# Will this change to a Trainium2 kernel pass its check?

The kernel runs 4 model parts in a row (lintf, samvit, mingru, tinystar) on the 8 cores of one Trainium2 chip. It is written with Tile and Bass and kept as a source tree under src/, which a build step joins into one file. The check builds it, runs it in the instruction-level simulator with the race detector on, and compares the outputs with a reference. The source before the change passes.

## The change

~~~diff
--- a/src/common/stream.py
+++ b/src/common/stream.py
@@ -1,6 +1,6 @@
 from dataclasses import dataclass
 from concourse import mybir
-RING = 3
+RING = 6
 MB = 1 << 20
 @dataclass
 class Piece:
--- a/src/schedule.py
+++ b/src/schedule.py
@@ -31,16 +31,12 @@
 }
 FEEDS = {
     "lintf.load": 2.4,
-    "lintf.scatter": 0.3,
-    "lintf.gather": 2.9,
-    "lintf.mlp2": 1.2,
-    "samvit.norm": 4.0,
-    "samvit.swap2": 2.0,
-    "samvit.swap3": 3.0,
-    "samvit.mlp2": 1.2,
-    "mingru.gather": 2.0,
-    "mingru.scatter": 1.0,
-    "mingru.swap": 1.0,
+    "lintf.scatter": 0.5,
+    "lintf.gather": 3.2,
+    "lintf.mlp2": 1.5,
+    "samvit.norm": 5.0,
+    "samvit.swap2": 2.4,
+    "samvit.swap3": 4.5,
 }
 JOBS = {
     "rest": lintf_stages.rest,
@@ -60,11 +56,11 @@
     "samvit.swap2": [("rest", 1), ("y0", 2)],
     "samvit.swap3": [("rest", 1)],
     "samvit.mlp0": [("rest", 1), ("mingru", 2)],
-    "mingru.gather": [("rest_mlp", 3)],
-    "mingru.scatter": [("rest_mlp", 1)],
-    "mingru.mlp0": [("rest_mlp", 1), ("keys", 1), ("tinystar", 2)],
-    "mingru.mlp2": [("keys", 1)],
-    "tinystar.route": [("keys", 4), ("y0", 2)],
+    "mingru.gather": [("rest_mlp", 4), ("keys", 1)],
+    "mingru.scatter": [("rest_mlp", 1), ("keys", 2)],
+    "mingru.mlp0": [("keys", 1), ("tinystar", 2)],
+    "mingru.mlp2": [("keys", 2)],
+    "tinystar.route": [("y0", 2)],
     "tinystar.gather": [("y1", 2), ("y2", 2)],
 }
 ORDERED = {mybir.EngineType.PE, mybir.EngineType.Activation, mybir.EngineType.DVE, mybir.EngineType.Pool, mybir.EngineType.SP}
~~~

## Review

The change raises RING in src/common/stream.py from 3 to 6 and changes FEEDS and the places of the rest_mlp and keys jobs in src/schedule.py. This read opens src/common/stream.py: what does RING size, and which waits or slots depend on it?

~~~text
$ cat -n src/common/stream.py | sed -n '1,80p'
1	from dataclasses import dataclass
2	from concourse import mybir
3	RING = 3
4	MB = 1 << 20
5	@dataclass
6	class Piece:
7	    slot: str
8	    cut: tuple
9	    src: object
10	    @property
11	    def mb(self):
12	        n = 2 / MB
13	        for d in self.src.shape:
14	            n *= d
15	        return n
16	def matrix(env, slot, name, step=1, parts=1):
17	    view = env.ins[name].rearrange("(k p) n -> p k n", p=128)
18	    k, n = view.shape[1:]
19	    ends = [(i, min(i + step, k)) for i in range(0, k, step)]
20	    cols = [slice(i * n // parts, (i + 1) * n // parts) for i in range(parts)]
21	    return [Piece(slot, (slice(None), slice(a, b), c), view[:, a:b, c]) for a, b in ends for c in cols]
22	class Stream:
23	    def __init__(self, tc, nc):
24	        self.tc, self.nc = tc, nc
25	        self.sems = [tc.alloc_semaphore(f"stream{i}") for i in range(RING)]
26	        self.count, self.gate, self.queue, self.allowance = 0, None, [], 0.0
27	    def add(self, pieces):
28	        self.queue += pieces
29	    def hold(self, inst):
30	        self.gate = inst
31	    def feed(self, env, mb):
32	        self.allowance += mb
33	        group = []
34	        while self.queue and self.queue[0].mb <= self.allowance + 1e-9:
35	            piece = self.queue.pop(0)
36	            self.allowance -= piece.mb
37	            if group and group[0].slot != piece.slot:
38	                self.issue(env[group[0].slot], group)
39	                group = []
40	            group.append(piece)
41	        if group:
42	            self.issue(env[group[0].slot], group)
43	    def issue(self, tile, pieces):
44	        turns = [(self.count + i) % RING for i in range(len(pieces))]
45	        self.count += len(pieces)
46	        done, used = {(self.sems[t], 16 * turns.count(t)): [tile] for t in set(turns)}, [0] * RING
47	        with self.tc.tile_critical(name=f"load{self.count}", done=done):
48	            section = self.tc.active_crit_inst
49	            for t, piece in zip(turns, pieces):
50	                if used[t]:
51	                    self.nc.sync.wait_ge(self.sems[t], 16 * used[t])
52	                used[t] += 1
53	                self.nc.sync.dma_start(tile[piece.cut], piece.src).then_inc(self.sems[t], 16)
54	        if self.gate is not None:
55	            info = mybir.DependencyInfo(mybir.DependencyClass.Sync, mybir.DependencyReason.DATA)
56	            self.tc.add_manual_dep(section, self.gate.ins.name, info, reason="the exchange goes first")
57	            self.gate = None
~~~

RING sets the number of stream semaphores (line 25), and issue at lines 43 to 53 deals pieces over them in turn, waiting on SP when a turn repeats in a group. This read opens src/schedule.py below the changed tables: how are FEEDS and the job table turned into order, and is anything left queued checked?

~~~text
$ cat -n src/schedule.py | sed -n '78,150p'
78	def run(env):
79	    for weights in (lintf_load.weights, samvit_load.weights, mingru_load.weights, tinystar_load.weights):
80	        env.stream.add(weights(env))
81	    env.feeds = FEEDS
82	    env.beside = Beside({name: job(env) for name, job in JOBS.items()}, PLACES)
83	    with env.tc.manual_schedule(engines=ORDERED):
84	        for name, step in STEPS:
85	            for early in AHEAD.get(name, ()):
86	                early(env)
87	            step(env)
88	        env.beside.finish()
89	    assert not env.stream.queue
90	    lintf_stages.store(env)
91	    samvit_stages.store(env)
92	    mingru_stages.store(env)
93	    tinystar_stages.store(env)
~~~

Line 89 asserts an empty stream queue, and lines 82 to 88 place jobs through Beside. Open hazards: leftover weights, slots loaded early over live tiles, jobs before their inputs. This lists the files of src: which modules are there for each part?

~~~text
$ wc -l src/*
    1 src/NAME
  206 src/build.py
   19 src/common/acts.py
   62 src/common/arena.py
   35 src/common/banks.py
   18 src/common/consts.py
   26 src/common/env.py
   68 src/common/exchange.py
   33 src/common/matmuls.py
   39 src/common/mlp.py
   54 src/common/norms.py
   22 src/common/ordering.py
   38 src/common/outputs.py
   38 src/common/pair_mlp.py
   10 src/common/project.py
   57 src/common/stream.py
   39 src/common/vectors.py
   13 src/lintf/config.py
   15 src/lintf/load.py
   30 src/lintf/mix.py
   11 src/lintf/mlp.py
   22 src/lintf/norm.py
   44 src/lintf/plan.py
   51 src/lintf/stages.py
   36 src/lintf/state.py
   20 src/main.py
   16 src/mingru/config.py
    8 src/mingru/load.py
   22 src/mingru/mlp.py
   19 src/mingru/norm.py
   28 src/mingru/plan.py
   29 src/mingru/scan.py
   38 src/mingru/stages.py
   42 src/samvit/attend.py
   16 src/samvit/config.py
   35 src/samvit/load.py
   12 src/samvit/mlp.py
   13 src/samvit/norm.py
   36 src/samvit/plan.py
   11 src/samvit/project.py
   25 src/samvit/qkv.py
   29 src/samvit/stages.py
   93 src/schedule.py
   62 src/tinystar/attend.py
   14 src/tinystar/cache.py
   18 src/tinystar/config.py
   15 src/tinystar/load.py
   23 src/tinystar/mlp.py
   19 src/tinystar/norm.py
   45 src/tinystar/plan.py
   32 src/tinystar/qkv.py
   25 src/tinystar/stages.py
 1732 total
~~~

The list names a plan.py for each part. A load fed before a slot's first stage may lie on a live tile, so the later weights matter most. In src/mingru/plan.py, which stage intervals do the weight slots carry?

~~~text
$ cat -n src/mingru/plan.py | sed -n '1,28p'
1	from src.common.arena import F32, Slot
2	from src.common.norms import scratch
3	from src.mingru.config import BLOCKS, CH, D, HID, HT, KT, MLP, N, OUT, SENT, TIME, VEC
4	def slots():
5	    a, pre, scan, end = "lintf.load", "samvit.norm", "mingru.scan", "mingru.mlp"
6	    out = VEC.slots(a, end) + OUT.slots(end, "tinystar.total") + scratch("mingru.n", KT, SENT, "mingru.norm", end, Slot)
7	    out += VEC.wide_slots("samvit.mlp", end, SENT, "mingru_g_a", "mingru_g_m")
8	    out += MLP.slots(a, end, end) + [Slot(f"mingru.w_{w}", (128, KT, CH), a, scan) for w in "yuf"]
9	    out += [Slot(f"mingru.{t}", (CH, TIME), scan, scan, F32) for t in ("gate", "keep", "drop", "feed", "trail", "side")]
10	    out += [
11	        Slot("mingru.w_o", (128, 8, D), pre, "mingru.project"),
12	        Slot("mingru.w_mgate", (128, KT, HID), pre, end),
13	        Slot("mingru.w_mup", (128, KT, HID), pre, end),
14	        Slot("mingru.w_mdown", (128, HT, D), pre, end),
15	        Slot("mingru.b_o", (KT, 128), a, "mingru.project"),
16	        Slot("mingru.f_bias", (128, 1), "samvit.mlp", scan, F32),
17	        Slot("mingru.hT", (128, KT, SENT), "mingru.norm", scan),
18	        Slot("mingru.h", (128, BLOCKS, KT * SENT), a, scan),
19	        Slot("mingru.yr", (128, SENT, KT), "mingru.norm", scan),
20	        Slot("mingru.xr", (128, N, KT), a, "mingru.project"),
21	        Slot("mingru.prod", (CH, 8, N), scan, scan),
22	        Slot("mingru.trails", (CH, 8, N), a, "mingru.project"),
23	        Slot("mingru.x1", (128, KT, N), "mingru.project", end, F32),
24	        Slot("mingru.act", (128, HT, N), end, end, F32),
25	        Slot("mingru.y", (128, KT, N), end, "tinystar.total"),
26	    ]
27	    return out
28	LANDINGS = ["mingru.h", "mingru.xr", "mingru.trails"] + MLP.landings
~~~

The mingru plan gave four weight slots that open only at samvit.norm. The last weights in the queue matter as well. In src/tinystar/plan.py, which stage intervals do the weight slots and the key tiles carry?

~~~text
$ cat -n src/tinystar/plan.py | sed -n '1,45p'
1	from src.common.arena import F32, Slot
2	from src.common.norms import scratch
3	from src.tinystar.config import BLOCKS, D, E, GROUP, HEADS, HID, HT, KEYS, KT, N, OUT, PAIRS, RUN, SEQS, VEC
4	def slots():
5	    a, pre, late, att, end = "lintf.load", "samvit.qkv", "samvit.attend", "tinystar.attend", "tinystar.total"
6	    out = VEC.slots(a, end) + OUT.slots(end, end) + scratch("tinystar.n", KT, N, "tinystar.norm", "tinystar.mlp", Slot)
7	    out += VEC.wide_slots("mingru.mlp", end, N, *VEC.rows)
8	    out += [
9	        Slot("tinystar.k", (RUN, N, BLOCKS, E), pre, "mingru.mlp"),
10	        Slot("tinystar.v", (RUN + 1, N, BLOCKS, E), pre, att),
11	        Slot("tinystar.kT", (128, PAIRS, KEYS + 7), "mingru.norm", att),
12	        Slot("tinystar.w_q", (128, KT, D), late, "tinystar.qkv"),
13	        Slot("tinystar.w_k", (128, KT, E), late, "tinystar.qkv"),
14	        Slot("tinystar.w_v", (128, KT, E), late, "tinystar.qkv"),
15	        Slot("tinystar.w_o", (128, KT, D), late, "tinystar.project"),
16	        Slot("tinystar.w_up", (128, KT, HID), late, "tinystar.mlp"),
17	        Slot("tinystar.w_down", (128, HT, D), late, "tinystar.mlp"),
18	        Slot("tinystar.b_q", (KT, 128), a, "tinystar.qkv"),
19	        Slot("tinystar.b_k", (1, E), a, "tinystar.qkv"),
20	        Slot("tinystar.v_bias", (1, E), a, "tinystar.qkv"),
21	        Slot("tinystar.b_o", (KT, 128), a, "tinystar.project"),
22	        Slot("tinystar.b_up", (HT, 128), a, "tinystar.mlp"),
23	        Slot("tinystar.b_down", (KT, 128), a, end),
24	        Slot("tinystar.yr", (128, 40, 4), "tinystar.norm", "tinystar.norm"),
25	        Slot("tinystar.x", (128, N, 4), a, "tinystar.project"),
26	        Slot("tinystar.h", (128, KT, N), "tinystar.norm", "tinystar.mlp"),
27	        Slot("tinystar.q", (128, PAIRS, GROUP), "mingru.norm", att),
28	        Slot("tinystar.v_new", (N, E), "tinystar.qkv", att),
29	        Slot("tinystar.top", (128, 8), att, att, F32),
30	        Slot("tinystar.p0", (128, KEYS + 7), att, att),
31	        Slot("tinystar.p1", (2 * GROUP, KEYS + 7), att, att),
32	        Slot("tinystar.pT0", (RUN + 1, BLOCKS, 128), pre, att),
33	        Slot("tinystar.pT1", (RUN + 1, BLOCKS, 2 * GROUP), pre, att),
34	        Slot("tinystar.mix_odd", (E, N, HEADS), att, att, F32),
35	        Slot("tinystar.mixT", (128, KT, N), att, "tinystar.project"),
36	        Slot("tinystar.xb", (128, KT, N), "tinystar.project", "tinystar.mlp"),
37	        Slot("tinystar.x1", (128, KT, N), "tinystar.project", end, F32),
38	        Slot("tinystar.h2", (128, 8, KT * N), a, "tinystar.mlp"),
39	        Slot("tinystar.hid", (128, HT, SEQS), "tinystar.mlp", "tinystar.mlp"),
40	        Slot("tinystar.part", (128, 8, KT, N), "tinystar.mlp", "tinystar.mlp"),
41	        Slot("tinystar.parts", (128, 8, KT * N), a, end),
42	        Slot("tinystar.y", (128, KT, N), end, end),
43	    ]
44	    return out
45	LANDINGS = ["tinystar.x", "tinystar.h2", "tinystar.parts"]
~~~

The plans showed four mingru weights from samvit.norm, tinystar.k and tinystar.v from samvit.qkv, and tinystar weight slots from samvit.attend. The new FEEDS load earlier, so piece sizes decide. What does the weights function in src/lintf/load.py queue, and in which order?

~~~text
$ grep -rnE 'matrix\(|Piece\(|def |return |for |\+=' src/lintf/load.py
5:def load(env):
7:    for rank in env.exchange.arms(mybir.EngineType.SP):
8:        for half, start in enumerate(FIRST_ROWS):
11:    issue(nc.scalar, VEC.pieces(env) + [row(env, "lintf.kv_bias", f"lintf_b_{b}", i * D) for i, b in enumerate("kv")])
13:def weights(env):
14:    for w, step in (("w_k", 2), ("w_v", 2), ("w_q", 2), ("w_o", 2), ("w_mup", 1), ("w_mdown", 2)):
15:        yield from matrix(env, f"lintf.{w}", f"lintf_{w}", step)
~~~

The lintf weights come first in the queue. In src/samvit/load.py, which pieces follow in the queue, and in which order?

~~~text
$ cat -n src/samvit/load.py | sed -n '1,35p'
1	from concourse import bass, mybir
2	from src.common.vectors import bias_rows, issue, row
3	from src.common.stream import matrix
4	from src.samvit.config import COLS, HEADS, MT, N, VEC
5	ALU = mybir.AluOpType
6	def hankel(pos, start):
7	    return bass.AP(pos.tensor, pos.offset + start, [[1, N], [pos.shape[1], HEADS], [1, N]])
8	def load_small(env):
9	    biases = bias_rows(env, "samvit", "b_q", "b_k", "b_o", "b_up", "b_down")
10	    issue(env.nc.gpsimd, VEC.pieces(env) + biases + [row(env, "samvit.v_bias", "samvit_b_v")])
11	def load_bias(env):
12	    pool, pos = env.nc.gpsimd, env["samvit.pos"]
13	    src = env.ins["samvit_pos_bias"]
14	    same = (src.shape[1] - 1) // 2 - (N - 1)
15	    for rank in env.exchange.arms(mybir.EngineType.Pool):
16	        shift = -N if rank % 2 else N
17	        for q, k, start in ((0, 0, same), (1, 1, same), (0, 1, same + shift), (1, 0, same - shift)):
18	            pool.dma_start(pos[q * N : (q + 1) * N, :, k, :], hankel(src, start))
19	def load_output(env):
20	    w_o = env["samvit.w_o"]
21	    for rank in env.exchange.arms(mybir.EngineType.SP):
22	        own = COLS * (rank % 2)
23	        for part, start in ((0, own), (1, COLS - own)):
24	            rows = env.ins["samvit_w_o"][start : start + COLS, :].rearrange("(k p) n -> p k n", p=128)
25	            for k in range(MT):
26	                env.nc.sync.dma_start(w_o[:, part * MT + k, :], rows[:, k, :])
27	def weights(env):
28	    for w, step, parts in (("w_q", 3, 1), ("w_k", 3, 1), ("w_v", 3, 1), ("w_up", 1, 2), ("w_down", 1, 1)):
29	        yield from matrix(env, f"samvit.{w}", f"samvit_{w}", step, parts)
30	def constants(env):
31	    nc, flip, ones = env.nc, env["samvit.flip"], env.consts["ones"]
32	    nc.gpsimd.memset(flip[:], 0.0)
33	    for lo in (0, N):
34	        block = flip[lo : lo + N, lo : lo + N]
35	        nc.gpsimd.affine_select(block, ones[lo : lo + N, 0:N], [[1, N]], ALU.is_equal, 0.0, base=1 - N, channel_multiplier=1)
~~~

The tinystar plan gave weight slots that open at samvit.attend and key slots that open at samvit.qkv. In src/tinystar/load.py, which pieces are queued, and in which order?

~~~text
$ cat -n src/tinystar/load.py | sed -n '1,15p'
1	from src.common.vectors import bias_rows, issue, row
2	from src.common.stream import Piece, matrix
3	from src.tinystar.config import N, RUN, VEC
4	def load_small(env):
5	    rows = [row(env, "tinystar.v_bias", "tinystar_b_v"), row(env, "tinystar.b_k", "tinystar_b_k")]
6	    issue(env.nc.gpsimd, VEC.pieces(env) + rows + bias_rows(env, "tinystar", "b_q", "b_o", "b_up", "b_down"))
7	def past(cache):
8	    return cache.rearrange("b o (p j) e -> p (b o) j e", p=RUN)
9	def weights(env):
10	    for c in "kv":
11	        view = past(env.ins[f"tinystar_{c}_past"])
12	        for i in range(0, N, 3):
13	            yield Piece(f"tinystar.{c}", (slice(RUN), slice(i, i + 3)), view[:, i : i + 3])
14	    for w, step in (("w_q", 1), ("w_k", 6), ("w_v", 6), ("w_o", 1), ("w_up", 3), ("w_down", 1)):
15	        yield from matrix(env, f"tinystar.{w}", f"tinystar_{w}", step)
~~~

The plans and load lines name sizes such as HID, HT, COLS, RUN and BLOCKS. Which values do the config.py files of src/ give them?

~~~text
$ grep -rnE '^(D|N|E|HID|HT|KT|COLS|CH|RUN|BLOCKS|HEADS|MT|WIN|ROWS|SENT|TIME|KEYS|PAIRS|SEQS|GROUP|CORES)\b.*=|^[A-Z_, ]+ = [0-9A-Z /*+,-]+$' src
src/tinystar/config.py:5:N, PAIRS, PAST, D, DIN, HEADS, E = 12, 6, 704, 768, 512, 12, 64
src/tinystar/config.py:6:SEQS, FIRST, SENT = 96, 224, 40
src/tinystar/config.py:7:HID = 3072 // 8
src/tinystar/config.py:8:KT, HT = D // 128, HID // 128
src/tinystar/config.py:9:RUN, BLOCKS = 88, 8
src/tinystar/config.py:10:KEYS = PAST + 1
src/tinystar/config.py:11:GROUP = 32
src/samvit/config.py:5:N, WIN, D, DIN, HEADS, E, HID = 64, 128, 768, 512, 6, 64, 1536
src/samvit/config.py:6:COLS = HEADS * E
src/samvit/config.py:7:KT, HT, MT = D // 128, HID // 128, COLS // 128
src/schedule.py:74:EXCHANGES = 24
src/common/outputs.py:16:CORES = 8
src/common/arena.py:5:ALIGN = 32
src/common/arena.py:6:SBUF_BYTES = 206 * 1024
src/common/arena.py:7:BANK_BYTES = 2048
src/common/stream.py:3:RING = 3
src/common/mlp.py:5:BANK = 512
src/common/exchange.py:2:CORES = 8
src/common/norms.py:7:WARM = 40
src/mingru/config.py:6:SENT, BLOCKS = 64, 5
src/mingru/config.py:7:TIME, D, CH, N, HID = 320, 512, 128, 40, 768
src/mingru/config.py:8:KT, HT = D // 128, HID // 128
src/lintf/config.py:5:ROWS, N, D, HEADS, E, HID = 128, 64, 512, 8, 64, 1024
src/lintf/config.py:6:KT, HT = D // 128, HID // 128
src/lintf/config.py:8:PAIRS = HEADS // 2
src/lintf/state.py:6:WIDE = E + 1
~~~

From config, plan and load lines the queue totals 4.0 lintf, 6.1875 samvit, 3.625 mingru, 5.625 tinystar, 19.4375 MB, under the new FEEDS sum 19.5; leftovers are excluded. Still open are the moved jobs. The keys job now starts at mingru.gather. In src/tinystar/cache.py, which tiles, banks and engines does each keys step use, and what does it need first?

~~~text
$ cat -n src/tinystar/cache.py | sed -n '1,14p'
1	from src.common.arena import BF16
2	from src.tinystar.config import BLOCKS, E, PAIRS, PAST, RUN
3	def turn_keys(env):
4	    nc, k, kT = env.nc, env["tinystar.k"], env["tinystar.kT"]
5	    nc.gpsimd.memset(env["tinystar.q"][:], 0.0)
6	    eye = env.consts["ident"][:RUN, :RUN]
7	    for i in range(PAIRS):
8	        ps = env.arena.bank([128, BLOCKS, RUN], BF16, "psK", "side")
9	        for j in range(BLOCKS):
10	            for odd in range(2):
11	                nc.tensor.transpose(ps[E * odd : E * odd + E, j, :], k[:, 2 * i + odd, j, :], eye)
12	        copy = nc.scalar.copy if i % 2 else nc.vector.tensor_copy
13	        copy(kT[:, i, 0:PAST].rearrange("p (j r) -> p j r", j=BLOCKS), ps[:])
14	        yield
~~~

The last lines showed psK taking one side bank per keys step. rest_mlp now takes four steps at mingru.gather and its last at mingru.scatter. In src/lintf/stages.py, what does rest_mlp run, and on which lane?

~~~text
$ cat -n src/lintf/stages.py | sed -n '1,51p'
1	from src.common.acts import switch
2	from src.common.ordering import warm
3	from src.lintf.config import FIRST_ROWS, MLP, N, OUT, VEC
4	from src.lintf.load import load
5	from src.lintf.mix import mix, query
6	from src.lintf.mlp import mlp
7	from src.lintf.norm import norm_columns, norm_rows
8	from src.lintf.state import parts, total
9	def prepare(env):
10	    load(env)
11	    env.at("lintf.load")
12	    env.nc.gpsimd.memset(env["lintf.v"][:], 1.0)
13	    env.nc.gpsimd.memset(env["lintf.sbd"][:], 0.0)
14	    env.nc.gpsimd.memset(env["lintf.kbd"][:], 0.0)
15	    warm(env, 14)
16	def first_norm(env):
17	    norm_rows(env, lambda: VEC.turn(env))
18	    VEC.widen(env, "lintf_g_m", "lintf_b_m")
19	def queries(env):
20	    query(env)
21	    warm(env, 8)
22	def attention(env):
23	    total(env)
24	    for _ in mix(env, 0, "ring"):
25	        warm(env, 2)
26	def second_part(env):
27	    ready = norm_columns(env, 0, "ring")
28	    MLP[0].swap(env)
29	    env.at("lintf.swap", ready)
30	    switch(env, "gelu")
31	    for i, ready in enumerate(mlp(env, 0, "ring")):
32	        env.at(f"lintf.mlp{i}", ready)
33	    switch(env, "exp")
34	def rest(env):
35	    for _ in mix(env, 1, "side"):
36	        yield
37	    yield
38	    norm_columns(env, 1, "side")
39	    yield
40	    MLP[1].swap(env)
41	    yield
42	def rest_mlp(env):
43	    yield from mlp(env, 1, "side")
44	    yield
45	def sends(env):
46	    for half, at in enumerate(FIRST_ROWS):
47	        yield from OUT[half].send(env, env[f"lintf.y{half}"])
48	def store(env):
49	    for half, at in enumerate(FIRST_ROWS):
50	        OUT[half].store(env, env.outs[0][at : at + 8 * N, :])
51	STEPS = [("lintf.load", prepare), ("lintf.norm", first_norm), ("lintf.kv", parts), ("lintf.q", queries), ("lintf.mix", attention), ("lintf.mlp", second_part)]
~~~

rest_mlp runs mlp for half 1 on the side lane too, and its final step now follows a keys step. The list of src names src/common/pair_mlp.py. In its run, which side banks stay live between the fourth and fifth rest_mlp steps, and what does the fifth write?

~~~text
$ cat -n src/common/pair_mlp.py | sed -n '1,38p'
1	from concourse import mybir
2	from src.common.arena import Slot
3	from src.common.banks import Banks
4	ADD = mybir.AluOpType.add
5	class PairMlp:
6	    def __init__(self, tag, kt, ht, n):
7	        self.tag, self.kt, self.ht, self.n = tag, kt, ht, n
8	        self.landings = [f"{tag}.h_other", f"{tag}.part_other"]
9	    def slots(self, start, first, last):
10	        wide, hid = (128, self.kt, self.n), (128, self.ht, self.n)
11	        out = [Slot(name, wide, start, last) for name in self.landings]
12	        out += [Slot(f"{self.tag}.{s}", wide, first, last) for s in ("h_own", "part")]
13	        return out + [Slot(f"{self.tag}.hid{s}", hid, first, last) for s in range(2)]
14	    def swap(self, env):
15	        own, other = env[f"{self.tag}.h_own"], env[f"{self.tag}.h_other"]
16	        env.exchange.route(other[:], lambda rank: [(rank ^ 1, other[:], own[:])])
17	    def run(self, env, first, down, x1, y, lane="ring", through=None):
18	        nc, tag = env.nc, self.tag
19	        hids, other = [env[f"{tag}.hid{s}"] for s in range(2)], env[f"{tag}.h_other"]
20	        first(env[f"{tag}.h_own"], hids[0])
21	        yield None
22	        if through:
23	            banks = Banks(env, self.kt, self.n, lane)
24	            through(other, hids[1], banks)
25	        else:
26	            first(other, hids[1])
27	            banks = Banks(env, self.kt, self.n, lane)
28	            down(hids[1], banks, False)
29	        yield None
30	        part, landed = env[f"{tag}.part"], env[f"{tag}.part_other"]
31	        ready = banks.copy(part)
32	        env.exchange.route(landed[:], lambda rank: [(rank ^ 1, landed[:], part[:])])
33	        banks = Banks(env, self.kt, self.n, lane)
34	        down(hids[0], banks, True)
35	        yield ready
36	        banks.add_to(x1, x1, ADD)
37	        yield None
38	        nc.vector.tensor_tensor(y, x1, landed[:], ADD)
~~~

Between the fourth and fifth rest_mlp steps no bank stays live: add_to at line 36 precedes the fourth yield, and the fifth writes y from x1 and landed. The room for three more semaphores stays open. The weight placement, the job counts and the side banks of rest_mlp were worked through; does the changed kernel pass?

## Verdict

1. RING goes from 3 to 6, FEEDS load earlier, keys and rest_mlp steps move earlier.
2. Leftovers: the queue totals 4.0 + 6.1875 + 3.625 + 5.625 = 19.4375 MB; FEEDS sum to 19.5, so the assert at schedule.py line 89 holds. Counts hold too: rest_mlp 4+1, keys 1+2+1+2.
3. SBUF: lintf.mlp2 reaches 7.6 MB, still in samvit.w_up. samvit.norm reaches 12.6, in the mingru weights, whose late slots open in that stage. swap2 reaches 15.0: tinystar.k (to 14.84) loads after samvit.qkv opened its slot. swap3 loads the rest, after samvit.attend. No load precedes its slot's interval.
4. Semaphores: stream.py lines 43 to 53 deal over six. Room for three more semaphores was not read; likely enough.
5. The heaviest risk, PSUM: keys draw a side bank between rest_mlp steps four and five. pair_mlp.py line 36 drains the banks before the fourth yield; line 38 needs none. This risk is closed.
6. Keys read tinystar.k, fully queued at swap2, before mingru.gather; kT and q open at mingru.norm.
7. Cross-core: the route stays in rest_mlp step three at mingru.gather, before its reader. No cycle of waits was found.

Forecast: passes.

## The check

~~~text
tile_stack_lintf_samvit_mingru_tinystar.py: 50 modules, 1573 lines
Relative error of output 0 in the simulator: 3.032e-03
Relative error of output 1 in the simulator: 4.171e-03
Relative error of output 2 in the simulator: 5.275e-03
Relative error of output 3 in the simulator: 5.823e-03
1 passed
~~~

## What the pass rests on

The run printed 1 passed, with relative errors from 3.032e-03 to 5.823e-03. The order to test is the drain at pair_mlp.py line 36 before the fourth yield. Which docs lines say how a tile with an explicit offset takes over the bytes of an earlier one that is still used later?

~~~text
$ grep -rnE 'offset=|released|tile slot|release of' docs/trainium-docs/programming-models/02-tile.md
(library or docs, not printed)
~~~

The Tile page, 02-tile.md, says of tiles placed with offset= that they may overlap, and that the first write to a tile waits until every tile written there before it has had its last use. So a late drain should hold up the keys transposes. In src/common/banks.py, on which engine does add_to read the banks, and how are they split?

~~~text
$ cat -n src/common/banks.py | sed -n '1,35p'
1	from src.common.arena import F32
2	from src.common.matmuls import chain, tile_bias
3	class Banks:
4	    def __init__(self, env, kt, n, lane="ring"):
5	        self.env, cut = env, kt // 2
6	        self.parts = [(env.arena.bank([128, hi - lo, n], F32, "psO", lane), lo, hi) for lo, hi in ((0, cut), (cut, kt))]
7	    def open(self, bias=None, residual=None):
8	        self.fresh = bias is None and residual is None
9	        for ps, lo, hi in self.parts:
10	            if bias is not None:
11	                tile_bias(self.env, ps[:], bias, (lo, hi))
12	            for m in range(lo, hi if residual is not None else lo):
13	                chain(self.env, ps[:, m - lo, :], [residual(m)], first=bias is None and m == lo, last=False)
14	        return self
15	    def add(self, w, rhs, ks, last=True):
16	        ks = list(ks)
17	        for ps, lo, hi in self.parts:
18	            for k in ks:
19	                for m in range(lo, hi):
20	                    opens, closes = self.fresh and k == ks[0] and m == lo, last and k == ks[-1] and m == hi - 1
21	                    inst = chain(self.env, ps[:, m - lo, :], [(w[:, k, m * 128 : (m + 1) * 128], rhs(k))], opens, closes)
22	        self.fresh = False
23	        return inst
24	    def copy(self, out):
25	        (a, lo, mid), (b, _, hi) = self.parts
26	        self.env.nc.scalar.copy(out[:, lo:mid, :], a[:])
27	        return self.env.nc.vector.tensor_copy(out[:, mid:hi, :], b[:])
28	    def settle(self, xb, x):
29	        for ps, lo, hi in self.parts:
30	            self.env.nc.scalar.copy(xb[:, lo:hi, :], ps[:])
31	        for ps, lo, hi in reversed(self.parts):
32	            self.env.nc.vector.tensor_copy(x[:, lo:hi, :], ps[:])
33	    def add_to(self, out, x, op):
34	        for ps, lo, hi in self.parts:
35	            self.env.nc.vector.tensor_tensor(out[:, lo:hi, :], ps[:], x[:, lo:hi, :], op)
~~~

banks.py lines 33 to 35 drain both banks with nc.vector, and lines 5 and 6 split them over two, so rest_mlp fills two side banks. With the drain moved past the fourth yield in pair_mlp.py, does the keys step at mingru.gather then block the build?

The drain add_to at pair_mlp.py line 36 stands before the fourth yield, so rest_mlp has emptied both side banks before the keys step that the change put behind it at mingru.gather. With the drain after the yield, psK takes one of these banks and its transposes on PE must wait for the last use, add_to on DVE at mingru.scatter. That stands behind the keys copy of step 0, also on DVE, which waits for the transposes. Tile's scheduler should find this cycle at the build: a deadlock.

~~~diff
--- a/src/common/pair_mlp.py
+++ b/src/common/pair_mlp.py
@@ -33,7 +33,7 @@
         banks = Banks(env, self.kt, self.n, lane)
         down(hids[0], banks, True)
         yield ready
+        yield None
         banks.add_to(x1, x1, ADD)
-        yield None
         nc.vector.tensor_tensor(y, x1, landed[:], ADD)
 
~~~

A deadlock at the build is likely: Tile's scheduler should report a psK tile waiting for a slot on whose bytes a psO tile is live; the add_to that frees it comes later on DVE. The 8 cores should never run.

~~~text
tile_stack_lintf_samvit_mingru_tinystar.py: 50 modules, 1573 lines
E   concourse.bass_interp.DeadlockException: Deadlock detected!
E   Tile psK_60_7666 (needed by I-7667, InstMatmult from src/tinystar/cache.py:11) is waiting for a slot of tag 'psK_60' (without tag= or offset=, a tile's tag is its name) of pool 'banks' (bufs=1); live tiles on the bytes of that tag's free slots: psO_58_7627.
E   If tiles on the same bytes must be live at the same time, give one of them other bytes, for example with offset= or a larger ring window.
Core 0 deadlocked waiting for tile slot psK_60_7666 (space=PSUM, bytes=262144, tag=Some("psK_60_banks_98")) in I-7667
(cores stuck: [0]; every core's waits and its program are in check.log)
1 failed
~~~

## Why

In src/common/pair_mlp.py, add_to reads both psO banks on DVE before the fourth yield, so rest_mlp needs neither side bank when the changed PLACES runs a keys step at mingru.gather. The changed kernel passed. With only that drain moved behind the fourth yield, Tile's scheduler stopped at the build: psK_60, needed by the transpose at src/tinystar/cache.py line 11, waited for bytes on which psO_58 was live. The drain then came in the fifth step, at mingru.scatter, behind the DVE copy of the first keys step, which needs the transposes. The runs do not isolate RING = 6 or the new FEEDS. In these runs, a keys step placed after rest_mlp's drain of its side banks held, and one placed between the filling of those banks and their drain deadlocked at the build.

Read before the verdict: src/common/stream.py:1-80, src/schedule.py:78-150, src/mingru/plan.py:1-28, src/tinystar/plan.py:1-45, src/samvit/load.py:1-35, src/tinystar/load.py:1-15, src/tinystar/cache.py:1-14, src/lintf/stages.py:1-51, src/common/pair_mlp.py:1-38.
